# Will this change to a Trainium2 kernel pass its check?

The kernel runs 3 model parts in a row (gpt2xl, stablelm, starcoder3) on the 8 cores of one Trainium2 chip. It is written with Tile and Bass and kept as a source tree under src/, which a build step joins into one file. The check builds it, runs it in the instruction-level simulator with the race detector on, and compares the outputs with a reference. The source before the change passes.

## The change

~~~diff
--- a/src/common/norm.py
+++ b/src/common/norm.py
@@ -28,11 +28,13 @@
     s.last(m.pool, mv, m.minus_half)
     return root, mark
 def centred(m, s, line, out, src, mv, *ready):
+    if line is m.pool:
+        line.settle()
     line.wait(*ready)
     if line is m.act:
         inst = m.nc.scalar.activation(out, src, ACT.Identity, bias=mv[:, 3:4], scale=mv[:, 2:3])
     else:
-        inst = m.nc.vector.tensor_scalar(out, src, mv[:, 0:1], mv[:, 2:3], ALU.subtract, ALU.mult)
+        inst = line.e.tensor_scalar(out, src, mv[:, 0:1], mv[:, 2:3], ALU.subtract, ALU.mult)
     mark = line.tick(inst)
     s.last(line, out, src, mv)
     return mark
--- a/src/gpt2xl/front.py
+++ b/src/gpt2xl/front.py
@@ -31,7 +31,7 @@
             b = int(step[1:] or 0)
             if step[0] == "S":
                 scaled[b] = norm1.statistics(m, s, b, x[b], centred.get(b - 2))
-                if b == 5:
+                if b == 6:
                     pads.attention(m, s)
                     pads.head24(m, s)
                     pads.later(m, s)
@@ -39,7 +39,7 @@
                 g_a = g_a or consts.turned(m, s, m.stage1, m.cols1, 0, 26, m.bank[4])
                 centred[b] = norm1.centre(m, s, b, scaled[b], xhat_free.get(b - 3))
                 if b == 5:
-                    loads.out(m, s, centred[5])
+                    loads.out(m, s, centred[4], centred[5])
                     loads.mlp(m, s)
             elif step == "T6":
                 turned[b] = head24.turn(m, s, centred[b], m.xhat[0][0:96, :], m.bank[0:2], g_a)
--- a/src/gpt2xl/norm1.py
+++ b/src/gpt2xl/norm1.py
@@ -8,7 +8,8 @@
     return norm.scales(m, s, mv, c.EPS, norm.stats(m, s, x, c.CHUNKS, st, mv, (loaded, mv_free)), bias=False)[0]
 def centre(m, s, b, scaled, xhat_free):
     x, _, mv, xhat = tiles(m, b)
-    return norm.centred(m, s, m.dve, xhat, x, mv, scaled, xhat_free)
+    line = m.pool if b in (1, 3, 5) else m.dve
+    return norm.centred(m, s, line, xhat, x, mv, scaled, xhat_free)
 def columns(m, gain, bias):
     return [lambda k, r, at=at: m.cols1[0:r, at + k:at + k + 1] for at in (gain, bias)]
 def turn(m, s, b, mark, cols):
--- a/src/schedule.py
+++ b/src/schedule.py
@@ -92,6 +92,7 @@
     with section(m, "finish_b") as s:
         finish.run(m, s, (2, 3, 4, 5), m.bank[0:4], c1.CHUNKS)
     exchanges.send_y0(m, x, 1)
+def stablelm_rest(m):
     with section(m, "hidden_b") as s:
         names = ((m.w3[:, :, 0:384], "w_q"), (m.w3[:, :, 384:416], "w_k"), (m.w3[:, :, 416:448], "w_v"))
         weights(m, s, [(t, "starcoder3_" + name) for t, name in names])
@@ -117,6 +118,7 @@
             down2.short_chunks(m, s, n, m.bank[4 + 2 * n:6 + 2 * n])
     down2.scatter(m, x, 1)
 def starcoder3(m, x):
+    stablelm_rest(m)
     stablelm_down(m, x)
     with section(m, "project3") as s:
         warm.keep(m, s, m.bank[7], 8)
--- a/src/starcoder3/plan.py
+++ b/src/starcoder3/plan.py
@@ -20,9 +20,9 @@
     m.mixc = p("mixc", "D", 18432, [128, 24, 24])
     m.h3T = [p(f"h3T{i}", "G", 8192 + 768 * i, [128, n, 24]) for i, n in enumerate((16, 8))]
     m.q3 = p("q3", "B", 0, [24, 448], F32)
-    m.q72 = p("q72", "B", 1792, [72, 128], F32)
-    m.kn = p("kn", "B", 2304, [3, 256], F32)
-    m.vn = p("vn", "B", 3328, [3, 256], F32)
+    m.q72 = p("q72", "H", 0, [72, 128], F32)
+    m.kn = p("kn", "H", 512, [3, 256], F32)
+    m.vn = p("vn", "H", 1536, [3, 256], F32)
     m.vnb = p("vnb", "B", 4352, [3, 256])
     m.turn = [p(f"turn{i}", "B", 4864 + 512 * i, [72, 128], F32) for i in range(2)]
     m.turn += [p(f"turn{i}", "D", i * 1024, [3, 256], F32) for i in (2, 3)]
@@ -39,7 +39,7 @@
     m.pnew = p("pnew", "G", 1600, [3, 72])
     m.mixT3 = p("mixT3", "G", 1792, [128, 72])
     m.rs = p("rs", "G", 1984, [128, 72], F32)
-    m.mixall = p("mixall", "G", 2304, [128, 8, 72])
+    m.mixall = p("mixall", "H", 2560, [128, 8, 72])
     m.b3w = p("b3w", "F", 17792, [24, 448])
     m.gained3 = p("gained3", "D", 4096, [128, c.KT, 24], F32)
     m.mv3 = p("mv3", "K", 2272, [24, 4], F32)
~~~

## Review

The diff moves q72, kn, vn and mixall of src/starcoder3/plan.py to region H, and moves other work across engines and sections. Which tiles lie in H next to the moved ones in this plan?

~~~text
$ cat -n src/starcoder3/plan.py | sed -n '1,60p'
1	from src.common.arena import F32
2	from src.starcoder3 import config as c
3	def place(m):
4	    p = m.arena.place
5	    m.KT3 = p("KT3", "A", 24576, [128, c.PAIRS, c.NJ, 128])
6	    m.Kn = p("Kn", "E", 0, [128, c.PAIRS, c.NJ, 128])
7	    m.V3 = p("V3", "E", 0, [128, c.PAIRS, c.NJ, 128])
8	    m.y0odd = p("y0odd", "B", 16896, [64, 1600])
9	    m.w3 = p("w3", "B", 20800, [128, c.KT, 448])
10	    m.wo3 = p("wo3", "C", 0, [128, c.KT, 384])
11	    m.p16 = [p(f"p16{n}", "D", 2048 * n, [128, 1024]) for n in range(2)]
12	    m.p8 = [p(f"p8{n}", "D", 4096 + 2048 * n, [64, 1024]) for n in range(2)]
13	    m.y2 = p("y2", "E", 0, [24, 8, 384])
14	    m.x3 = p("x3", "D", 8192, [24, c.D])
15	    m.xhat3 = p("xhat3", "D", 14336, [24, 2048])
16	    m.y3 = p("y3", "D", 0, [24, 384])
17	    m.x3own = p("x3own", "D", 1024, [24, 384])
18	    m.q3low = p("q3low", "H", 0, [24, 448], F32)
19	    m.y3low = p("y3low", "H", 1792, [24, 384], F32)
20	    m.mixc = p("mixc", "D", 18432, [128, 24, 24])
21	    m.h3T = [p(f"h3T{i}", "G", 8192 + 768 * i, [128, n, 24]) for i, n in enumerate((16, 8))]
22	    m.q3 = p("q3", "B", 0, [24, 448], F32)
23	    m.q72 = p("q72", "B", 1792, [72, 128], F32)
24	    m.kn = p("kn", "B", 2304, [3, 256], F32)
25	    m.vn = p("vn", "B", 3328, [3, 256], F32)
26	    m.vnb = p("vnb", "B", 4352, [3, 256])
27	    m.turn = [p(f"turn{i}", "B", 4864 + 512 * i, [72, 128], F32) for i in range(2)]
28	    m.turn += [p(f"turn{i}", "D", i * 1024, [3, 256], F32) for i in (2, 3)]
29	    m.qr = p("qr", "B", 5888, [72, 128])
30	    m.kr = p("kr", "B", 6144, [3, 256])
31	    m.qT3 = p("qT3", "B", 6656, [128, 72])
32	    m.kT3 = p("kT3", "B", 6816, [128, 2, 3])
33	    m.mx3 = [p(f"mx3{i}", "B", 6848 + 160 * i, [128, 72]) for i in range(3)]
34	    m.snb = p("snb", "B", 7328, [3, 72])
35	    m.diag = p("diag", "B", 7488, [72, 72])
36	    m.neg72 = p("neg72", "B", 7648, [72, 1], F32)
37	    m.bo3w = p("bo3w", "B", 7680, [24, 384])
38	    m.P3 = p("P3", "G", 0, [128, c.NJ, c.NS])
39	    m.pnew = p("pnew", "G", 1600, [3, 72])
40	    m.mixT3 = p("mixT3", "G", 1792, [128, 72])
41	    m.rs = p("rs", "G", 1984, [128, 72], F32)
42	    m.mixall = p("mixall", "G", 2304, [128, 8, 72])
43	    m.b3w = p("b3w", "F", 17792, [24, 448])
44	    m.gained3 = p("gained3", "D", 4096, [128, c.KT, 24], F32)
45	    m.mv3 = p("mv3", "K", 2272, [24, 4], F32)
46	    m.cosb = p("cosb", "K", 3040, [72, 64])
47	    m.sinb = p("sinb", "K", 3168, [72, 64])
48	    m.ss = p("ss", "K", 3296, [72, 2, 64], F32)
49	    m.st3 = p("st3", "K", 1952, [24, 6, 6], F32)
50	    m.pick8 = p("pick8", "K", 3808, [64, 24])
51	    m.mask3 = p("mask3", "K", 3872, [3, 2, 3, 12])
~~~

q3low is placed at H 0 and y3low at H 1792 (lines 18 and 19), so the new q72, kn and vn overlap q3low, while vn and mixall overlap y3low. Where in src/ are q3low, y3low, q72, kn, vn, mixall and q3 read or written, and which other tiles are placed in H?

~~~text
$ grep -rnE 'q3low|y3low|\bm\.(q72|kn|vn|mixall|q3)\b|"H"' src
src/starcoder3/output.py:6:        src = m.mixall.rearrange("p c (g t x) -> p g x c t", g=2, t=3)[:, g]
src/starcoder3/output.py:8:    s.last(m.dve, m.mixall, m.mixc)
src/starcoder3/output.py:12:    gemm.summed(m, s, m.y3, low, high, m.y3low, mark, bank)
src/starcoder3/values.py:26:    x.gather(m.mixall, m.mixT3, "R p n -> S p R n")
src/starcoder3/project.py:6:    gemm.summed(m, s, m.q3, low, high, m.q3low, mark, bank)
src/starcoder3/project.py:8:    x.scatter(m.q72, m.q3[:, 0:384].rearrange("t (h e) -> t h e", h=3), "R (S t) h e -> S (R t h) e")
src/starcoder3/project.py:9:    x.scatter(m.kn, m.q3[:, 384:416], "R (S t) n -> S t (R n)")
src/starcoder3/project.py:10:    x.scatter(m.vn, m.q3[:, 416:448], "R (S t) n -> S t (R n)")
src/starcoder3/plan.py:18:    m.q3low = p("q3low", "H", 0, [24, 448], F32)
src/starcoder3/plan.py:19:    m.y3low = p("y3low", "H", 1792, [24, 384], F32)
src/starcoder3/plan.py:22:    m.q3 = p("q3", "B", 0, [24, 448], F32)
src/starcoder3/plan.py:23:    m.q72 = p("q72", "B", 1792, [72, 128], F32)
src/starcoder3/plan.py:24:    m.kn = p("kn", "B", 2304, [3, 256], F32)
src/starcoder3/plan.py:25:    m.vn = p("vn", "B", 3328, [3, 256], F32)
src/starcoder3/plan.py:42:    m.mixall = p("mixall", "G", 2304, [128, 8, 72])
src/starcoder3/rotary.py:17:    q = turned(m, s, m.dve, halves(m.qr), halves(m.q72), 72, m.turn[0:2])
src/starcoder3/rotary.py:30:    m.pool.tick(m.nc.gpsimd.tensor_copy(m.vnb, m.vn))
src/starcoder3/rotary.py:31:    s.last(m.pool, m.vnb, m.vn)
src/starcoder3/rotary.py:32:    return turned(m, s, m.pool, halves(m.kr), halves(m.kn), 3, m.turn[2:4])
src/schedule.py:166:    phase(m, 13, [*m.p16, *m.p8, *m.recv2, m.q72, m.kn, m.vn, m.mixall, m.y1all, m.y2], starcoder3)
src/common/tables.py:14:    m.stage2 = p("stage2", "H", 768, [80, 128])
src/gpt2xl/plan.py:26:    m.xres = p("xres", "H", 0, [96, c.D], F32)
src/gpt2xl/plan.py:33:    m.stage1 = p("stage1", "H", 0, [26, 128])
src/gpt2xl/plan.py:34:    m.stage1b = p("stage1b", "H", 256, [3, 128])
src/gpt2xl/plan.py:35:    m.stage1c = p("stage1c", "H", 512, [33, 128])
~~~

The grep showed q3low summed at src/starcoder3/project.py line 6, the scatters at lines 8 to 10, y3low and mixall in src/starcoder3/output.py, the gather in values.py line 26, and stage1, stage2 and xres in H. The phase call at line 166 of src/schedule.py lists the moved tiles. What do the phases and sections in src/schedule.py do around the hunks?

~~~text
$ cat -n src/schedule.py | sed -n '88,167p'
88	def stablelm_up(m, x):
89	    with section(m, "hidden_a") as s:
90	        for f in range(3):
91	            hidden2.run(m, s, f, m.bank[4 + 2 * (f % 2):6 + 2 * (f % 2)])
92	    with section(m, "finish_b") as s:
93	        finish.run(m, s, (2, 3, 4, 5), m.bank[0:4], c1.CHUNKS)
94	    exchanges.send_y0(m, x, 1)
95	    with section(m, "hidden_b") as s:
96	        names = ((m.w3[:, :, 0:384], "w_q"), (m.w3[:, :, 384:416], "w_k"), (m.w3[:, :, 416:448], "w_v"))
97	        weights(m, s, [(t, "starcoder3_" + name) for t, name in names])
98	        wide = lambda name: m.ins["starcoder3_" + name][None, :].partition_broadcast(24)
99	        m.stream.load(s, m.b3w, [(m.b3w[:, a:a + n], wide(name)) for a, name, n in ((0, "b_q", 384), (384, "b_k", 32), (416, "b_v", 32))])
100	        m.stream.load(s, m.bo3w, [(m.bo3w, wide("b_o"))])
101	        for f in range(3, c2.FT):
102	            hidden2.run(m, s, f, m.bank[4 + 2 * (f % 2):6 + 2 * (f % 2)])
103	        down2.pad(m, s)
104	def stablelm_down(m, x):
105	    for n in range(4):
106	        with section(m, f"down2_{n}") as s:
107	            if not n:
108	                weights(m, s, [(m.wo3, "starcoder3_w_o")])
109	            down2.chunk(m, s, n, m.bank[n])
110	        if n % 2:
111	            enter3.gather_parts(m, x, n // 2)
112	    down2.scatter(m, x, 0)
113	    with section(m, "down2_4") as s:
114	        m.act.tick(m.nc.scalar.activation(m.warm, m.minus_half, mybir.ActivationFunctionType.Exp))
115	        s.last(m.act, m.warm, m.minus_half)
116	        for n in range(2):
117	            down2.short_chunks(m, s, n, m.bank[4 + 2 * n:6 + 2 * n])
118	    down2.scatter(m, x, 1)
119	def starcoder3(m, x):
120	    stablelm_down(m, x)
121	    with section(m, "project3") as s:
122	        warm.keep(m, s, m.bank[7], 8)
123	        ready = enter3.centre(m, s, enter3.rows(m, s, m.bank[0:4]))
124	        warm.keep(m, s, m.bank[7], 6)
125	        h3 = enter3.turn(m, s, ready, m.bank[0])
126	        warm.keep(m, s, m.bank[7], 5)
127	        project3.run(m, s, h3, m.bank[1])
128	    project3.scatter(m, x)
129	    with section(m, "finish2") as s:
130	        for n in range(2):
131	            down2.finish(m, s, n, m.bank[2 + 2 * n:4 + 2 * n])
132	    down2.send(m, x)
133	    with section(m, "scores3") as s:
134	        past, new = m.bank[1:3], m.bank[3]
135	        turned = rotary3.key(m, s)
136	        views, marks = scores3.past_scores(m, s, rotary3.query(m, s, m.bank[0]), past)
137	        new_mark = scores3.new_scores(m, s, rotary3.key_columns(m, s, m.bank[4], turned), new)
138	        m.sp.wait(new_mark)
139	    exchanges.store_y0(m, 1)
140	    with section(m, "values3") as s:
141	        mark = scores3.minus_max(m, s, views, marks, new_mark, new, past, m.bank[0])
142	        marks = scores3.exponentials(m, s, views, mark, new, past)
143	        values3.run(m, s, marks, m.bank[4], m.bank[5])
144	        warm.keep(m, s, m.bank[7], 12)
145	    values3.gather(m, x)
146	    with section(m, "output3") as s:
147	        m.sp.wait(output3.run(m, s, m.bank[6]))
148	    down2.store(m)
149	    output3.send(m, x)
150	def phase(m, sems, outs, *stages):
151	    with exchange.opened(m, outs, sems) as cc:
152	        x = exchange.Phase(m, cc)
153	        for stage in stages:
154	            stage(m, x)
155	        assert x.used == sems
156	def run(m):
157	    prologue(m)
158	    front.run(m)
159	    with section(m, "vectors") as s:
160	        consts.turned(m, s, m.stage1c, m.cols1, 30, 33, m.bank[6])
161	        consts.turned(m, s, m.stage2, m.cols2, 0, 80, m.bank[7])
162	    phase(m, 5, [m.mixown, m.K24, m.V24], gpt2xl_attention)
163	    phase(m, 2, m.h2T, gpt2xl_middle)
164	    gpt2xl_up(m)
165	    phase(m, 11, [*m.recv, m.h1T, m.y0odd, *m.y0all], gpt2xl_down, stablelm_up)
166	    phase(m, 13, [*m.p16, *m.p8, *m.recv2, m.q72, m.kn, m.vn, m.mixall, m.y1all, m.y2], starcoder3)
~~~

Schedule lines 119 to 166 list q72, kn, vn and mixall in the outs opened for the whole phase, and hidden_b now falls inside that phase. Hazards: overlap of q72 with q3low, of mixall and vn with y3low, of the phase outs with what hidden_b uses, xres in H, and centred on gpsimd. Where are exchange.opened, section, Arena.place and settle defined?

~~~text
$ grep -rnE 'def (opened|section|place|settle|last|tick|wait|summed|live|bounds|open|claim|alloc|free|scatter|gather|start|out|attention|head24|later|weights|tile)\b|^class ' src
src/starcoder3/values.py:25:def gather(m, x):
src/starcoder3/project.py:7:def scatter(m, x):
src/starcoder3/plan.py:3:def place(m):
src/schedule.py:19:def weights(m, s, names, *after):
src/common/arena.py:16:class Bank:
src/common/arena.py:21:class Arena:
src/common/arena.py:28:    def place(self, name, zone, at, shape, dtype=BF16):
src/common/gemm.py:38:def summed(m, s, out, low, high, tmp, mark, bank):
src/common/lines.py:2:class Line:
src/common/lines.py:6:    def tick(self, inst):
src/common/lines.py:10:    def wait(self, *marks):
src/common/lines.py:18:    def settle(self):
src/common/lines.py:20:class Section:
src/common/lines.py:23:    def last(self, line, *tensors):
src/common/lines.py:35:def section(m, name):
src/common/stream.py:3:class Stream:
src/common/tables.py:2:def place(m):
src/common/exchange.py:4:class Phase:
src/common/exchange.py:10:    def gather(self, out, src, pattern, **sizes):
src/common/exchange.py:14:    def scatter(self, out, src, pattern, **sizes):
src/common/exchange.py:31:def opened(m, outs, sems):
src/build.py:43:class Module:
src/build.py:181:    def place(name):
src/gpt2xl/config.py:11:def place(b):
src/gpt2xl/front.py:7:def start(m):
src/gpt2xl/head24.py:31:def gather(m, x):
src/gpt2xl/plan.py:3:def place(m):
src/gpt2xl/pads.py:5:def attention(m, s):
src/gpt2xl/pads.py:16:def head24(m, s):
src/gpt2xl/pads.py:26:def later(m, s):
src/gpt2xl/loads.py:17:def head24(m, s):
src/gpt2xl/loads.py:24:def out(m, s, *after):
src/stablelm/down.py:25:def scatter(m, x, j):
src/stablelm/plan.py:3:def place(m):
src/stablelm/enter.py:37:def gather(m, x):
src/stablelm/hidden.py:7:def weights(m, s):
~~~

The schedule lines read so far do not show what q3low and q72 need of each other in time. In what order does src/starcoder3/project.py, found by the grep for q3low, write q3low, read it and issue the scatters into q72, kn and vn?

~~~text
$ cat -n src/starcoder3/project.py | sed -n '1,20p'
1	from src.common import gemm
2	from src.starcoder3 import config as c
3	def run(m, s, ready, bank):
4	    pairs = [(m.ident[0:24, 0:24], m.b3w)] + [(m.h3T[k // 16][:, k % 16, :], m.w3[:, k, :]) for k in range(c.KT)]
5	    (low, high), mark = gemm.twins(m, s, 24, 448, bank, pairs, ready[0], late=(17, ready[1]))
6	    gemm.summed(m, s, m.q3, low, high, m.q3low, mark, bank)
7	def scatter(m, x):
8	    x.scatter(m.q72, m.q3[:, 0:384].rearrange("t (h e) -> t h e", h=3), "R (S t) h e -> S (R t h) e")
9	    x.scatter(m.kn, m.q3[:, 384:416], "R (S t) n -> S t (R n)")
10	    x.scatter(m.vn, m.q3[:, 416:448], "R (S t) n -> S t (R n)")
~~~

Project.py sums into q3 through q3low at line 6 and only then defines the scatters from q3 into q72, kn and vn at lines 8 to 10. The definition grep pointed to Phase, gather, scatter and opened in src/common/exchange.py. What semaphores order an out tile, and can another rank write it before q3low has been read?

~~~text
$ cat -n src/common/exchange.py | sed -n '1,60p'
1	from concourse import mybir
2	from concourse.replica_groups import get_cc_xor_peer_info
3	CHIP = [list(range(8))]
4	class Phase:
5	    def __init__(self, m, cc):
6	        self.m, self.cc, self.used = m, cc, 0
7	    def slot(self):
8	        self.used += 1
9	        return self.cc.sems[self.used - 1]
10	    def gather(self, out, src, pattern, **sizes):
11	        sem = self.slot()
12	        inc = self.cc.remote_dma_broadcast_einops(out, src, remote_sem=sem, repeat=pattern, sizes=sizes)
13	        self.cc.wait_inc(sem, inc, acquire=[out])
14	    def scatter(self, out, src, pattern, **sizes):
15	        sem = self.slot()
16	        inc = self.cc.remote_dma_broadcast_einops(out, src, remote_sem=sem, rearrange=pattern, sizes=sizes)
17	        self.cc.wait_inc(sem, inc, acquire=[out])
18	    def to_rank0(self, out, src):
19	        cc, sem, m = self.cc, self.slot(), self.m
20	        peers = [get_cc_xor_peer_info(rank, rank) for rank in range(1, 8)]
21	        for arm in m.tc.SwitchCoreId([mybir.EngineType.Pool]):
22	            rank = arm.logical % 8
23	            if rank:
24	                peer = get_cc_xor_peer_info(arm.logical, rank, node_id_4=arm.node_id_4)
25	                cc.remote_dma(out[rank], src, remote_sem=sem, pid=peer.peer_pid, routing_id=peer.peer_routing_id,
26	                              dma_engine_mask=peer.peer_dma_mask)
27	            else:
28	                cc.wait_entry_barrier(synchronizes=[out])
29	                cc.wait_inc(sem, sum(p.peer_dma_mask.bit_count() for p in peers), acquire=[out])
30	        m.nc.sync.dma_start(out[0], src)
31	def opened(m, outs, sems):
32	    return m.tc.collective(replica_groups=CHIP, sems=sems, shared_outs=outs)
~~~

Exchange.py lines 31 and 32 give the outs to collective as shared_outs, and lines 13 and 17 name the out in acquire= of wait_inc; those lines do not show when its memory is claimed. Where does lib/concourse define collective, the entry barrier and shared_outs?

~~~text
$ grep -rnE 'shared_outs|def collective\b|def wait_entry_barrier|def wait_inc\b|entry_barrier|def remote_dma_broadcast_einops' lib/concourse
(library or docs, not printed)
~~~

The grep pointed to lib/concourse/tile.py lines 671 to 727 for the collective class with its shared_outs and wait_inc, and to lines 938 to 994 for its entry-barrier waits. What does that class say of the release of out memory on the peers at entry and of remote writes that land before wait_inc?

~~~text
$ cat -n lib/concourse/tile.py | sed -n '655,734p'
(library or docs, not printed)
~~~

Tile.py 655 to 734 showed that a collective's transfers take the entry-barrier wait once in each basic block, and that the class keeps a list of the barrier's signals; the claim on overlapping memory was not shown. The definition grep pointed to Arena.place in src/common/arena.py lines 21 to 28. Does placing a tile over another make Tile order their accesses, and how large are the zones?

~~~text
$ cat -n src/common/arena.py | sed -n '1,60p'
1	from concourse import mybir
2	BF16, F32 = mybir.dt.bfloat16, mybir.dt.float32
3	P = 128
4	SLAB = 212_800
5	ZONE = dict(
6	    A=0,
7	    B=41_600,
8	    C=84_800,
9	    D=129_856,
10	    E=149_824,
11	    F=166_720,
12	    G=186_688,
13	    H=202_112,
14	    K=208_512,
15	)
16	class Bank:
17	    def __init__(self, nc, n):
18	        self.f32 = nc.alloc_psum_tensor(f"bank{n}", [P, 512], F32)[:]
19	        self.bf16 = self.f32.bitcast(BF16)
20	        self.freed = ()
21	class Arena:
22	    def __init__(self, nc):
23	        self.nc = nc
24	        self.base = (nc.sbuf_base + 31) // 32 * 32
25	        self.slab = nc.alloc_sbuf_tensor("slab", [P, SLAB], mybir.dt.uint8)
26	        self.bank = [Bank(nc, n) for n in range(8)]
27	        self.whole = {b.f32.tensor.name: b.f32 for b in self.bank}
28	    def place(self, name, zone, at, shape, dtype=BF16):
29	        size = 4 if dtype == F32 else 2
30	        for n in shape[1:]:
31	            size *= n
32	        start = ZONE[zone] + at
33	        assert start % 32 == 0 and start + size <= SLAB, (name, start, size)
34	        t = self.nc.alloc_sbuf_tensor_at(name, list(shape), dtype, offset=self.base + start)[:]
35	        self.whole[t.tensor.name] = t
36	        return t
~~~

Arena.place computes a fixed address, so zone H starts at 202112 and q72 and q3low both start there. The definition grep gave summed at line 38 of src/common/gemm.py. Which engine writes q3low, which reads it, and do any lines there wait on another core before that read?

~~~text
$ cat -n src/common/gemm.py | sed -n '18,60p'
18	    m.pe.wait(*ready, *bank.freed)
19	    n = len(pairs)
20	    for k, (lhsT, rhs) in enumerate(pairs):
21	        if k == late[0]:
22	            m.pe.wait(late[1])
23	        inst = m.nc.tensor.matmul(parts[k % 2], lhsT, rhs, start=k < 2, stop=k >= n - 2, tile_position=(0, 64 * (k % 2)))
24	    mark = m.pe.tick(inst)
25	    _listed(m, s, [bank], pairs)
26	    return parts, mark
27	def beside(m, s, rows, cols, banks, chains, *ready):
28	    outs = [bank.f32[a:a + rows, 0:cols] for bank, a in zip(banks, (0, 64))]
29	    m.pe.wait(*ready, *banks[0].freed, *banks[1].freed)
30	    n = len(chains[0])
31	    for k in range(n):
32	        for g in range(2):
33	            lhsT, rhs = chains[g][k]
34	            inst = m.nc.tensor.matmul(outs[g][:, 0:rhs.shape[-1]], lhsT, rhs, start=k == 0, stop=k == n - 1, tile_position=(0, 64 * g))
35	    mark = m.pe.tick(inst)
36	    _listed(m, s, banks, [*chains[0], *chains[1]])
37	    return outs, mark
38	def summed(m, s, out, low, high, tmp, mark, bank):
39	    m.act.wait(mark)
40	    a = m.act.tick(m.nc.scalar.copy(tmp, low))
41	    m.dve.wait(a)
42	    d = m.dve.tick(m.nc.vector.tensor_tensor(out, tmp, high, mybir.AluOpType.add))
43	    bank.freed = (a, d)
44	    s.last(m.act, tmp, bank.f32)
45	    s.last(m.dve, out, tmp, bank.f32)
~~~

Gemm.py lines 39 to 45 showed ACT writing q3low, DVE reading it and no wait there on another core. The earlier grep pointed to lib/concourse/tile.py lines 938 to 994 for the barrier wait that precedes a remote write. Does a scatter wait there for anything later than the entry signals, such as the receiver's own use of overlapping bytes?

~~~text
$ cat -n lib/concourse/tile.py | sed -n '925,1003p'
(library or docs, not printed)
~~~

The trigger at tile.py lines 980 to 999 takes the entry-barrier wait, if it is the collective's first operation in its basic block, and those lines name no later event on the receiver, so the q3low overlap has no order in those lines; whether Tile refuses it at build was not shown. From the same file, which lines check, refuse or reorder accesses to out memory between the entry signal and wait_inc?

~~~text
$ grep -rnE 'overlap|entry signal|barrier_signals|before the entry|after the entry|raise .*(shared|peer|remote)|alias|peers? (may|can|could) (write|overwrite)' lib/concourse/tile.py
(library or docs, not printed)
~~~

The grep of tile.py listed places that mention barrier signals and overlaps, but those lines show no refusal or reordering of a local access after the entry signal. The q3low overlap is worked through; hidden_b against the phase outs, xres and the front hunks stay open. Does the check report unordered accesses to H?

## Verdict

1. The change moves q72, kn, vn and mixall to zone H, starts hidden_b inside the last phase, and moves the centring of blocks 1, 3 and 5 in src/gpt2xl/norm1.py to gpsimd.
2. q72 takes H 0 to 512 (72 x 128 F32: 128 x 4), kn 512 to 1536, vn 1536 to 2560. q3low (plan.py line 18) takes H 0 to 1792 (448 x 4). Arena.place (arena.py lines 28 to 36) fixes addresses.
3. Before, the three lay in B at 1792 to 4352, past q3, which ends at 1792, and apart from q3low.
4. schedule.py line 166 opens the phase with these outs. Inside it, project3 makes ACT write q3low and DVE read it (gemm.py lines 40 and 42), then scatters run. The send takes the entry-barrier wait (tile.py line 994) if no earlier operation of the collective in the same basic block has taken it, the lines read there show no wait for later work on the receiver, and exchange.py line 17 names the out in acquire= after the send. A peer that finishes project3 first can write q72, kn or vn while q3low here is still in use. This weighs most: a data race.
5. mixall at 2560 to 3712 overlaps y3low at 1792 to 3328, as vn does. output.py reads mixall into mixc at lines 6 to 8 before y3low at line 12; the full order was not read, so it stays open.
6. Open, unread: hidden_b against phase outs, xres in H, the pads and loads waits, settle. A build refusal also stays possible, as no line read excludes it; likely less than the race.

Forecast: data race.

## The check

~~~text
tile_stack_gpt2xl_stablelm_starcoder3.py: 44 modules, 1667 lines
E   concourse.bass_interp.WorkerRaceCondition: Worker process crashed during simulation: 1 (exit code 1), 2 (exit code 1), 3 (exit code 1), 4 (exit code 1), 5 (exit code 1), 6 (exit code 1), 7 (exit code 1), 8 (exit code 1)
E   Worker 1 raised bass_rust.RaceCondition: Multi-core race on timed_kernel/q72_237: prior op issued by core 0, current op issued by core 2 (detected on core 0)
E   WRITE(timed_kernel/q72_237) without proper synchronization with prior op READ(timed_kernel/q3low_231) which is core 0 DVE instruction #232, but this WRITE is only synchronized with core 0 DVE instructions through #217.
E   Prior Instruction I-4118 : DVE TensorTensor wait:S[line_pe]>=179 out=[dt.float32@timed_kernel/q3_236_set:[[448, 24], [1, 448]]] in=[dt.float32@timed_kernel/q3low_231_set:[[448, 24], [1, 448]], dt.float32@bank1_set+32768:[[512, 24], [1, 448]]] op=AluOpType.add  update:S[line_dve]++1 layer=timed_kernel
E   Current Instruction I-4135 :  PL RemoteDMABroadcastHostgenTriggerAnt wait:S[DMAHOSTGEN1_88]>=112 out=[dt.float32@timed_kernel/q72_237_set:[[128, 72], [1, 128]]] in=[dt.float32@timed_kernel/q3_236_set:[[448, 24], [1, 384]]] contiguous_bytes=512 remote_sem=115 remote_sem_name=collective_1_88 local_sem_update=SyncUpdate(sync_type='semaphore', id=135, ant_name='DMAHOSTGEN1_88', update_mode='sem-add-imm', update_value=16, update_reg=None) src_stride_d=786432 src_stride_i=262144 src_stride_j=512 dst_stride_s=2359296 dst_stride_i=786432 dst_stride_j=262144 dim_i=3 dim_j=3 dst_shared=False cce=0 cce_dtype=0 replica_group_size=8 port_peer_only=False  layer=timed_kernel
E   Prior READ AP: PhysicalAccessPattern(ap=[[448, 24], [1, 448]], offset=0, dtype=dt.float32, dynamic_ap_info=None, memref='timed_kernel/q3low_231', memsetref='timed_kernel/q3low_231_set', shape_register=None, bass_ap=None)
E   Current WRITE AP: PhysicalAccessPattern(ap=[[384, 3], [128, 3], [1, 128]], offset=2304, dtype=dt.float32, dynamic_ap_info=None, memref='timed_kernel/q72_237', memsetref='timed_kernel/q72_237_set', shape_register=None, bass_ap=None)
E   Shadow view of prior READ:2075
E   Shadow view of current WRITE:2106
E   Prior Instruction Traceback:
E     File "test_sim_stack_gpt2xl_stablelm_starcoder3.py", line 1161, in test_tile_stack_gpt2xl_stablelm_starcoder3
E       _rtest()
E     File "test_sim_stack_gpt2xl_stablelm_starcoder3.py", line 867, in test_tile_stack_gpt2xl_stablelm_starcoder3
E       _ret = tile_stack_gpt2xl_stablelm_starcoder3_kernel(tc, ins, outs)
E     File "src/main.py:30, in tile_stack_gpt2xl_stablelm_starcoder3_kernel
E       schedule__run(m)
E     File "src/schedule.py:168, in schedule__run
E       schedule__phase(m, 13, [*m.p16, *m.p8, *m.recv2, m.q72, m.kn, m.vn, m.mixall, m.y1all, m.y2], schedule__starcoder3)
E     File "src/schedule.py:156, in schedule__phase
E       stage(m, x)
E     File "src/schedule.py:129, in schedule__starcoder3
E       starcoder3_project__run(m, s, h3, m.bank[1])
E     File "src/starcoder3/project.py:6, in starcoder3_project__run
E       common_gemm__summed(m, s, m.q3, low, high, m.q3low, mark, bank)
E     File "src/common/gemm.py:42, in common_gemm__summed
E       d = m.dve.tick(m.nc.vector.tensor_tensor(out, tmp, high, common_gemm__mybir.AluOpType.add))
E   Current Instruction Traceback:
E     File "test_sim_stack_gpt2xl_stablelm_starcoder3.py", line 1161, in test_tile_stack_gpt2xl_stablelm_starcoder3
E       _rtest()
E     File "test_sim_stack_gpt2xl_stablelm_starcoder3.py", line 867, in test_tile_stack_gpt2xl_stablelm_starcoder3
E       _ret = tile_stack_gpt2xl_stablelm_starcoder3_kernel(tc, ins, outs)
E     File "src/main.py:30, in tile_stack_gpt2xl_stablelm_starcoder3_kernel
E       schedule__run(m)
E     File "src/schedule.py:168, in schedule__run
E       schedule__phase(m, 13, [*m.p16, *m.p8, *m.recv2, m.q72, m.kn, m.vn, m.mixall, m.y1all, m.y2], schedule__starcoder3)
E     File "src/schedule.py:156, in schedule__phase
E       stage(m, x)
E     File "src/schedule.py:130, in schedule__starcoder3
E       starcoder3_project__scatter(m, x)
E     File "src/starcoder3/project.py:8, in starcoder3_project__scatter
...
E       trigger = self.tc.nc.gpsimd.remote_dma_broadcast_einops(
E     File "concourse/bass.py", line 830, in remote_dma_broadcast_einops
E   (The other workers' errors are in this exception's `raised`, and on stderr.)
1 failed
~~~

## Finding the cause

Yes: the check reports core 2's scatter into q72 against core 0's DVE read of q3low in the sum of gemm.py line 42. A new place for q3low must be free, and the phase outs now overlap hidden_b in time, so which tiles does src/stablelm/plan.py put in zones B, D, E and H?

~~~text
$ cat -n src/stablelm/plan.py | sed -n '1,60p'
1	from src.common.arena import F32
2	from src.stablelm import config as c
3	def place(m):
4	    p = m.arena.place
5	    m.wg = p("wg", "C", 0, [128, c.KT, 640])
6	    m.wu = p("wu", "C", 20480, [128, c.KT, 640])
7	    m.wgu = p("wgu", "C", 40960, [128, c.KT, 128])
8	    m.wd2 = p("wd2", "A", 0, [128, c.FT, c.D])
9	    m.xhatl = p("xhatl", "F", 2048, [96, c.D])
10	    m.h1own = [p(f"h1own{j}", "G", 13952 + 512 * j, [128, c.KT, 16]) for j in range(2)]
11	    m.h1T = p("h1T", "B", 0, [128, 16, 256])
12	    m.gained = p("gained", "F", 0, [128, 2, 256], F32)
13	    m.part2 = [p(f"part2{n}", "B", 8448 + 2048 * n, [128, 1024]) for n in range(2)] + [p("part22", "B", 12544, [128, c.D])]
14	    m.hid2 = [p(f"hid2{i}", "G", 1920 * i, [128, n, c.T]) for i, n in enumerate((5, 1))]
15	    m.silu = [p(f"silu{i}", "G", 2304 + 768 * i, [128, c.T], F32) for i in range(2)]
16	    m.recv2 = [p(f"recv2{j}", "F", 9600 + 4096 * j, [128, c.D]) for j in range(2)]
17	    m.y1 = p("y1own", "G", 4096, [96, c.D])
18	    m.st2 = p("st2", "K", 1824, [96, 5, 6], F32)
19	    m.mv2 = p("mv2", "K", 2272, [96, 4], F32)
~~~

Those lines put h1T at B 0, 16 x 256 x 2 = 8192 bytes, wg and wu in C, wd2 in A, and nothing in H, D or E. To judge a place for q3low and the other phase outs, which lines of src/ read or write h1T, the xres tile, recv2, y1all, y2 and wd2?

~~~text
$ grep -rnE '\bm\.(h1T|xres|recv2|y1all|y2|wd2|gained|xhatl|part2)\b|"y1all|"bcols|"warm"' src
src/starcoder3/output.py:15:    x.gather(m.y2, m.y3, "R t n -> S t R n")
src/starcoder3/output.py:16:    m.nc.sync.dma_start(m.outs[2], m.y2.rearrange("t r n -> t (r n)"))
src/starcoder3/plan.py:13:    m.y2 = p("y2", "E", 0, [24, 8, 384])
src/starcoder3/enter.py:7:    x.gather(m.p16[n], m.part2[n][1:33:2, :], "R p n -> S (R p) n")
src/starcoder3/enter.py:8:    x.gather(m.p8[n], m.part2[n][33:49:2, :], "R p n -> S (R p) n")
src/schedule.py:58:        weights(m, s, [(m.wd2, "stablelm_w_down")], mark)
src/schedule.py:167:    phase(m, 11, [*m.recv, m.h1T, m.y0odd, *m.y0all], gpt2xl_down, stablelm_up)
src/schedule.py:168:    phase(m, 13, [*m.p16, *m.p8, *m.recv2, m.q72, m.kn, m.vn, m.mixall, m.y1all, m.y2], starcoder3)
src/common/tables.py:13:    m.warm = p("warm", "K", 1728, [128, 1], F32)
src/common/tables.py:17:    m.y1all = m.nc.dram_tensor("y1all", [256, 2048], BF16)[:, :]
src/gpt2xl/norm2.py:11:    ready = [norm.centred(m, s, line, m.xhat2[:, a:b], m.xres[:, a:b], mv, one)
src/gpt2xl/norm2.py:22:    mark = m.pool.tick(m.nc.gpsimd.tensor_tensor(m.xres, m.xres, m.rowd, ALU.add))
src/gpt2xl/norm2.py:23:    s.last(m.pool, m.xres, m.rowd)
src/gpt2xl/project.py:7:    m.pool.tick(m.nc.gpsimd.tensor_tensor(m.xres, m.xown, m.rowb, ALU.add))
src/gpt2xl/project.py:8:    s.last(m.pool, m.xres, m.xown, m.rowb)
src/gpt2xl/project.py:29:        mark = m.dve.tick(nc.vector.tensor_tensor(m.xres[:, a:a + size], ps, m.xres[:, a:a + size], ALU.add))
src/gpt2xl/project.py:33:        mark = m.dve.tick(nc.vector.bn_stats(m.st[0][0:c.ROWS, n, :], m.xres[:, a:a + size]))
src/gpt2xl/project.py:34:    s.last(m.dve, m.xres, m.st[0])
src/gpt2xl/plan.py:26:    m.xres = p("xres", "H", 0, [96, c.D], F32)
src/gpt2xl/finish.py:14:            out, x = m.y0[lo:lo + n, a:a + size], m.xres[lo:lo + n, a:a + size]
src/gpt2xl/finish.py:17:            s.last(m.dve, use[g].f32, m.xres, m.y0)
src/stablelm/down.py:12:    pairs = [(units(m, f)[:, 0:128], m.wd2[0:c.frows(f), f, a:a + 512]) for f in range(c.FT)]
src/stablelm/down.py:14:    flip.copied(m, s, (m.dve, m.act)[n % 2], m.part2[n // 2][:, a % 1024:a % 1024 + 512], ps, mark, bank)
src/stablelm/down.py:17:    chains = [[(units(m, f)[:, 128:192], m.wd2[0:c.frows(f), f, cols[g]]) for f in range(c.FT)] for g in range(2)]
src/stablelm/down.py:20:        flip.copied(m, s, line, m.part2[2][0:64, cols[g]], outs[g], mark, banks[g])
src/stablelm/down.py:23:    m.pool.tick(m.nc.gpsimd.memset(m.part2[2][64:128, :], 0.0))
src/stablelm/down.py:24:    s.last(m.pool, m.part2[2])
src/stablelm/down.py:27:        out = m.recv2[0][:, 1024 * n:1024 * n + 1024] if not j else m.recv2[1]
src/stablelm/down.py:28:        x.scatter(out, m.part2[n], "R (S a) n -> S (R a) n")
src/stablelm/down.py:36:            m.nc.tensor.matmul(outs[g], rows_of(m, 16 * j, 32), m.recv2[j][:, a:a + 512], start=not j, stop=False, tile_position=at)
src/stablelm/down.py:44:    s.last(m.pe, m.pick, m.ident, m.y0, *m.recv2, *(b.f32 for b in banks))
src/stablelm/down.py:47:    x.gather(m.y1all, m.y1[OWN, :], "R (j a) n -> S (j R a) n", j=2)
src/stablelm/down.py:49:    m.nc.sync.dma_start(m.outs[1], m.y1all[0:192, :], cond=m.pid == 0, max_dma_last_dim=2048)
src/stablelm/plan.py:8:    m.wd2 = p("wd2", "A", 0, [128, c.FT, c.D])
src/stablelm/plan.py:9:    m.xhatl = p("xhatl", "F", 2048, [96, c.D])
src/stablelm/plan.py:11:    m.h1T = p("h1T", "B", 0, [128, 16, 256])
src/stablelm/plan.py:12:    m.gained = p("gained", "F", 0, [128, 2, 256], F32)
src/stablelm/plan.py:13:    m.part2 = [p(f"part2{n}", "B", 8448 + 2048 * n, [128, 1024]) for n in range(2)] + [p("part22", "B", 12544, [128, c.D])]
src/stablelm/plan.py:16:    m.recv2 = [p(f"recv2{j}", "F", 9600 + 4096 * j, [128, c.D]) for j in range(2)]
src/stablelm/enter.py:14:    st, mv, out, y = m.st2[OWN, :, :], m.mv2[OWN, :], m.xhatl[OWN, :], m.y0[OWN, :]
(46 lines in all)
~~~

The grep, cut short of its 46 lines, showed xres in src/gpt2xl/finish.py lines 14 and 17, recv2 written by the scatter in down.py line 28 and, in the lines printed, h1T only in the phase list and the plan. The earlier grep of definitions gave weights in src/stablelm/hidden.py; what memory does hidden run read and write there?

~~~text
$ cat -n src/stablelm/hidden.py | sed -n '1,50p'
1	from concourse import mybir
2	from src.common import gemm
3	from src.common.stream import tiled
4	from src.stablelm import config as c
5	ACT = mybir.ActivationFunctionType
6	ALU = mybir.AluOpType
7	def weights(m, s):
8	    g, u = m.ins["stablelm_w_gate"], m.ins["stablelm_w_up"]
9	    m.stream.load(s, m.wg, tiled(m.wg, g[:, 0:640]))
10	    m.stream.load(s, m.wu, tiled(m.wu, u[:, 0:640]))
11	    m.stream.load(s, m.wgu, tiled(m.wgu[:, :, 0:64], g[:, 640:704]) + tiled(m.wgu[:, :, 64:128], u[:, 640:704]))
12	def run(m, s, f, banks):
13	    nc, out = m.nc, []
14	    for w, bank in ((m.wg, banks[0]), (m.wu, banks[1])) if f < 5 else ((m.wgu, banks[0]),):
15	        cols = slice(128 * f, 128 * f + 128) if f < 5 else slice(0, 128)
16	        pairs = [(w[:, k, cols], m.h1T[:, 0:12, 16 * k:16 * k + 16]) for k in range(c.KT)]
17	        out.append((bank.f32[:, 0:c.T], gemm.chain(m, s, bank.f32[:, 0:c.T], bank, pairs)))
18	    r, gate, up = (128, out[0][0], out[-1][0]) if f < 5 else (64, out[0][0][0:64, :], out[0][0][64:128, :])
19	    tmp, hid = m.silu[f % 2][0:r, :], m.hid2[f // 5]
20	    m.act.wait(out[0][1], *m.silu_free[f % 2])
21	    a = m.act.tick(nc.scalar.activation(tmp, gate, ACT.Silu))
22	    m.dve.wait(a, out[-1][1])
23	    d = m.dve.tick(nc.vector.tensor_tensor(hid[0:r, f % 5, :], tmp, up, ALU.mult))
24	    banks[0].freed, banks[1].freed, m.silu_free[f % 2] = (a, d) if f == 5 else (a,), (d,), (d,)
25	    s.last(m.act, banks[0].f32, m.silu[f % 2])
26	    s.last(m.dve, banks[f < 5].f32, m.silu[f % 2], hid)
27	    return out[-1][1]
~~~

Whether the remaining phase outs in D and E collide with anything still in use during hidden_b was not shown by those lines. Line 26 of src/gpt2xl/plan.py holds xres; which tiles does that plan put in zones B, D, E, F and H?

~~~text
$ cat -n src/gpt2xl/plan.py | sed -n '1,70p'
1	from src.common.arena import F32
2	from src.gpt2xl import config as c
3	def place(m):
4	    p = m.arena.place
5	    m.hT = [p(f"hT{h}", "D", h * 9984, [128, c.KT, c.HALF]) for h in range(2)]
6	    m.h2T = [p(f"h2T{h}", "D", h * 9984, [128, 8, c.KT, 48]) for h in range(2)]
7	    m.recv = [p(f"recv{b}", "D", b * 3200, [128, c.D]) for b in range(c.BLOCKS)]
8	    m.wqk = [p(f"wqk{i}", "E", 3328 * i, [128, c.KT, 128]) for i in range(3)]
9	    m.wv = p("wv", "E", 9984, [128, c.KT, 192])
10	    m.w24 = p("w24", "E", 14976, [128, c.KT, 192])
11	    m.xt = [p(f"xt{b}", "A", 3200 * b, [128, c.D]) for b in range(c.BLOCKS)]
12	    m.xhat = [p(f"centred{i}", "F", 3072 + 3200 * i, [128, c.D]) for i in range(3)]
13	    m.PT = [p(f"PT{i}", "F", 7680 + 4608 * i, [128, 6, c.HALF]) for i in range(2)]
14	    m.mix = [p(f"mix{h}", "F", 16896 + 1536 * h, [128, 3, 192]) for h in range(2)]
15	    m.mixown = p("mixown", "F", 0, [96, 8, 192])
16	    m.mixT = p("mixT", "F", 4096, [128, c.KT, 96])
17	    m.xhat2 = p("xhat2", "F", 7680, [96, c.D])
18	    m.h2own = p("h2own", "F", 10880, [128, 2, c.KT, 48])
19	    m.part = [p(f"part{b}", "F", 3200 * b, [128, c.D]) for b in range(c.BLOCKS)]
20	    m.QT = [p(f"QT{h}", "G", 2304 * h, [128, c.SLOTS, c.HALF]) for h in range(2)]
21	    m.KTr = [p(f"KTr{h}", "G", 4608 + 2304 * h, [128, c.SLOTS, c.HALF]) for h in range(2)]
22	    m.V = p("V", "G", 9216, [128, c.BLOCKS, c.SLOTS, 65])
23	    m.hid = [p(f"hid{h}", "G", 5376 * h, [128, 6, c.HALF]) for h in range(2)]
24	    m.hid6 = [p(f"hid6{h}", "G", 5376 * h + 4608, [128, c.HALF]) for h in range(2)]
25	    m.y0 = p("y0own", "G", 10752, [96, c.D])
26	    m.xres = p("xres", "H", 0, [96, c.D], F32)
27	    m.wo = p("wo", "A", 0, [128, c.KT, c.D])
28	    m.wup = p("wup", "B", 0, [128, c.KT, c.FF])
29	    m.wdn = p("wdn", "B", 20800, [128, 6, c.D])
30	    m.wdn6 = p("wdn6", "B", 40000, [128, 400])
31	    m.wup6 = p("wup6", "F", 13408, [128, c.KT, 128])
32	    m.rowd = p("rowd", "G", 10752, [96, c.D])
33	    m.stage1 = p("stage1", "H", 0, [26, 128])
34	    m.stage1b = p("stage1b", "H", 256, [3, 128])
35	    m.stage1c = p("stage1c", "H", 512, [33, 128])
36	    m.st = [p(f"st{i}", "K", at, [128, 4, 6], F32) for i, at in enumerate((2304, 2112))]
37	    m.mv = [p(f"mv{i}", "K", at, [128, 4], F32) for i, at in enumerate((2400, 2208))]
38	    m.mx = [p(f"mx{i}", "K", at, [128, 3, 2], F32) for i, at in enumerate((1760, 1824))]
39	    m.negm = p("negm", "K", 2432, [128, c.SLOTS, c.BLOCKS])
40	    m.rinv = [p(f"rinv{i}", "K", at, [128, 3], F32) for i, at in enumerate((2496, 2240))]
41	    m.bv = p("bv", "K", 2528, [128, 192])
42	    last_head(m, p)
43	def last_head(m, p):
44	    m.xown = p("xown", "C", 0, [96, c.D])
45	    m.rowb = p("rowb", "C", 3200, [96, c.D])
46	    m.hTown = p("hTown", "C", 6400, [128, c.KT, 96])
47	    m.b24 = p("b24", "C", 8896, [96, 192])
48	    m.qkv24 = p("qkv24", "C", 9280, [96, 192])
49	    m.kT24 = p("kT24", "C", 9664, [64, 96])
50	    m.tables = [p(f"table{i}", "C", 9856 + 3072 * i, [96, 768], F32) for i in range(2)]
51	    m.bounds = [p(f"bound{i}", "C", 16000 + 32 * i, [96, 1], F32) for i in range(4)]
52	    m.masks24 = [p(f"mask24{i}", "C", 16128 + 1536 * i, [96, 768]) for i in range(2)]
53	    m.K24 = p("K24", "C", 19200, [128, 8, 96])
54	    m.V24 = p("V24", "C", 20736, [96, 8, 65])
55	    m.qT24 = p("qT24", "C", 21792, [128, 96])
56	    m.P24 = p("P24", "C", 21984, [96, 8, 96])
57	    m.negm24 = p("negm24", "C", 23520, [96, 1])
58	    m.mx24 = p("mx24", "C", 23552, [96, 2], F32)
59	    m.rinv24 = p("rinv24", "C", 23584, [96, 1], F32)
60	    m.mix24 = p("mix24", "C", 23616, [96, 64])
~~~

Hidden.py line 16 reads h1T in hidden_b, which is in B 0 to 8192, and the gpt2xl plan puts xres at H 0, with stage1, stage1b and stage1c in H too. To settle y3low against mixall and vn, does src/starcoder3/output.py order the sum into y3low after the last read of mixall?

~~~text
$ cat -n src/starcoder3/output.py | sed -n '1,22p'
1	from src.common import gemm
2	from src.starcoder3 import config as c
3	def run(m, s, bank):
4	    v, marks = m.nc.vector, []
5	    for g in range(2):
6	        src = m.mixall.rearrange("p c (g t x) -> p g x c t", g=2, t=3)[:, g]
7	        marks.append(m.dve.tick(v.tensor_copy(m.mixc[:, 12 * g:12 * g + 12, :].rearrange("p x (c t) -> p x c t", c=8), src)))
8	    s.last(m.dve, m.mixall, m.mixc)
9	    one = m.ident[0:24, 0:24]
10	    pairs = [(one, m.x3own), (one, m.bo3w)] + [(m.mixc[:, h, :], m.wo3[:, h, :]) for h in range(24)]
11	    (low, high), mark = gemm.twins(m, s, 24, 384, bank, pairs, *marks)
12	    gemm.summed(m, s, m.y3, low, high, m.y3low, mark, bank)
13	    return marks[0]
14	def send(m, x):
15	    x.gather(m.y2, m.y3, "R t n -> S t R n")
16	    m.nc.sync.dma_start(m.outs[2], m.y2.rearrange("t r n -> t (r n)"))
~~~

Whether vn has been read before y3low is written was not shown by those lines, because the read of vn lies in rotary.py line 30. What does src/starcoder3/values.py, named by the first grep at line 26, wait for before the gather into mixall?

~~~text
$ cat -n src/starcoder3/values.py | sed -n '1,28p'
1	from concourse import mybir
2	from src.common import gemm
3	from src.starcoder3 import config as c
4	ALU = mybir.AluOpType
5	def run(m, s, marks, total, mix):
6	    nc = m.nc
7	    out = mix.f32
8	    m.pe.wait(*marks, *mix.freed)
9	    pairs = [(m.ones, m.P3[:, j, :]) for j in range(c.NJ)] + [(m.ones[0:3, :], m.pnew)]
10	    m.dve.wait(gemm.chain(m, s, total.f32[:, 0:72], total, pairs))
11	    rs = m.dve.tick(nc.vector.reciprocal(m.rs, total.f32[:, 0:72]))
12	    total.freed = (rs,)
13	    s.last(m.dve, total.f32)
14	    for a in range(c.PAIRS):
15	        cols = slice(12 * a, 12 * a + 12)
16	        for j in range(c.NJ):
17	            nc.tensor.matmul(out[:, cols], m.V3[:, a, j, :], m.P3[:, j, cols], start=j == 0, stop=False)
18	        g = 128 * (a // 3)
19	        inst = nc.tensor.matmul(out[:, cols], m.vnb[:, g:g + 128], m.pnew[:, cols], start=False, stop=True)
20	    m.dve.wait(m.pe.tick(inst), rs)
21	    mark = m.dve.tick(nc.vector.tensor_tensor(m.mixT3, out[:, 0:72], m.rs, ALU.mult))
22	    mix.freed = (mark,)
23	    s.last(m.pe, m.V3, m.vnb, mix.f32)
24	    s.last(m.dve, m.mixT3, m.rs, mix.f32)
25	def gather(m, x):
26	    x.gather(m.mixall, m.mixT3, "R p n -> S p R n")
~~~

The order of an engine's accesses between sections was not shown by any line so far, and q3low in a new place depends on it. The definition grep gave Line, settle and section in src/common/lines.py; what orders the end of one section before the next, and what does settle do?

~~~text
$ cat -n src/common/lines.py | sed -n '1,60p'
1	from contextlib import contextmanager
2	class Line:
3	    def __init__(self, m, name, engine, step=1):
4	        self.name, self.e, self.sem, self.step = name, engine, m.tc.alloc_semaphore("line_" + name), step
5	        self.n, self.seen, self.part = 0, {}, None
6	    def tick(self, inst):
7	        inst.then_inc(self.sem, self.step)
8	        self.n += self.step
9	        return self, self.n, self.part
10	    def wait(self, *marks):
11	        for mark in marks:
12	            if mark is None or mark[2] != self.part or self.seen.get(mark[0].name, 0) >= mark[1]:
13	                continue
14	            self.seen[mark[0].name] = mark[1]
15	            self.e.wait_ge(mark[0].sem, mark[1])
16	    def mark(self):
17	        return self, self.n, self.part
18	    def settle(self):
19	        self.wait(self.mark())
20	class Section:
21	    def __init__(self, m, serial):
22	        self.m, self.ends, self.serial = m, {}, serial
23	    def last(self, line, *tensors):
24	        for t in tensors:
25	            name = t.tensor.name
26	            self.ends.setdefault(name, [self.m.arena.whole[name], {}])[1][line.name] = (line, line.n)
27	    def fill(self, done):
28	        for t, by in self.ends.values():
29	            for line, n in by.values():
30	                done.setdefault((line.sem, n), []).append(t)
31	        for line in self.m.lines:
32	            if line.n:
33	                done.setdefault((line.sem, line.n), [])
34	@contextmanager
35	def section(m, name):
36	    done, s = {}, Section(m, m.sections)
37	    m.sections += 1
38	    for line in m.lines:
39	        line.n, line.seen, line.part = 0, {}, s.serial
40	    with m.tc.tile_critical(name=name, done=done):
41	        yield s
42	        s.fill(done)
43	def make(m):
44	    nc = m.nc
45	    m.sections = 0
46	    m.pe, m.act, m.dve, m.pool, m.sp = (
47	        Line(m, n, e) for n, e in (("pe", nc.tensor), ("act", nc.scalar), ("dve", nc.vector), ("pool", nc.gpsimd), ("sp", nc.sync)))
48	    m.lines = [m.pe, m.act, m.dve, m.pool, m.sp]
~~~

Lines.py showed that each section is a tile_critical with per-tensor ends and that settle waits for the engine's own mark; output.py showed PE taking the DVE marks of the mixall copies before y3low is written. Zone H, by the first grep, also holds xres and the stage tiles. Does q3low at H 3712, clear of the receive tiles, pass?

The race detector names core 2's remote write of q72 against core 0's DVE read of q3low, in the sum of gemm.py line 42 called at project.py line 6. The change in src/starcoder3/plan.py put q72 at H 0, kn at H 512 and vn at H 1536, inside or across q3low at H 0 to 1792. These outs are given as shared_outs where schedule.py opens the phase, and the phase's first sends, in stablelm_down, come before project3 in the source. Core 2 finished its own project3 and issued the scatter of project.py line 8 while nothing ordered that write after core 0's DVE instruction 232; the message says it was synchronized through 217 only. Before the change the three tiles lay in zone B.

~~~diff
--- a/src/starcoder3/plan.py
+++ b/src/starcoder3/plan.py
@@ -15,7 +15,7 @@
     m.xhat3 = p("xhat3", "D", 14336, [24, 2048])
     m.y3 = p("y3", "D", 0, [24, 384])
     m.x3own = p("x3own", "D", 1024, [24, 384])
-    m.q3low = p("q3low", "H", 0, [24, 448], F32)
+    m.q3low = p("q3low", "H", 3712, [24, 448], F32)
     m.y3low = p("y3low", "H", 1792, [24, 384], F32)
     m.mixc = p("mixc", "D", 18432, [128, 24, 24])
     m.h3T = [p(f"h3T{i}", "G", 8192 + 768 * i, [128, n, 24]) for i, n in enumerate((16, 8))]
~~~

The race on q72 and q3low should go, since q3low takes H 3712 to 5504 (448 x 4 = 1792), past mixall's end at 3712 and within zone H of 6400 bytes. The kernel likely passes; y3low still overlaps mixall and vn but is written after their reads. The front hunks were not read.

~~~text
tile_stack_gpt2xl_stablelm_starcoder3.py: 44 modules, 1667 lines
Relative error of output 0 in the simulator: 3.959e-03
Relative error of output 1 in the simulator: 5.571e-03
Relative error of output 2 in the simulator: 6.179e-03
1 passed
~~~

## Why

In src/starcoder3/plan.py the change placed q72, kn and vn at H 0, 512 and 1536, each sharing bytes with q3low at H 0 to 1792. In project3, ACT writes q3low and DVE reads it (src/common/gemm.py lines 40 and 42), but nothing ordered a peer's scatter into q72 after that read: the race detector names core 2's write against core 0's DVE instruction 232, synchronized only through 217. With q3low alone moved to H 3712, the kernel passed; the runs do not isolate kn or vn.

To carry away: here q3low, a scratch tile used in project3, raced when it shared bytes with q72, which peers write, and held when its bytes were apart from q72, kn and vn, as in the source before the change and the version that passed.

Read before the verdict: src/starcoder3/plan.py:1-60, src/schedule.py:88-167, src/starcoder3/project.py:1-20, src/common/exchange.py:1-60, lib/concourse/tile.py:655-734, src/common/arena.py:1-60, src/common/gemm.py:18-60, lib/concourse/tile.py:925-1003.
